# Will this change to a Trainium2 kernel pass its check?

The kernel runs 3 model parts in a row (tinystar, lstm, stablelm) on the 8 cores of one Trainium2 chip. It is written with Tile and Bass and kept as a source tree under src/, which a build step joins into one file. The check builds it, runs it in the instruction-level simulator with the race detector on, and compares the outputs with a reference. The source before the change passes.

## The change

~~~diff
--- a/src/common/arena.py
+++ b/src/common/arena.py
@@ -6,9 +6,9 @@
     "act": (17 * KB, 47616),
     "ring": (17 * KB + 47616, 63 * KB),
     "raw": (80 * KB + 47616, 16 * KB),
-    "keys": (96 * KB + 47616, 64 * KB),
+    "keys": (96 * KB + 47616, 64 * KB + 128),
 }
-END = 160 * KB + 47616
+END = 160 * KB + 47616 + 128
 class Region:
     def __init__(self, arena, name, start, size):
         self.arena, self.name, self.at, self.end = arena, name, start, start + size
--- a/src/common/consts.py
+++ b/src/common/consts.py
@@ -9,8 +9,8 @@
         self.ones = region.take("ones", [1, 2 * P], BF16)
         self.core = region.take("core_col", [P, 1], F32)
         self.minus_half = region.take("minus_half", [P, 1], F32)
+        ident32 = self.ident32 = region.take("ident32", [P, P], F32)
         scratch = arena.region("ring")
-        ident32 = scratch.take("ident32", [P, P], F32)
         count = scratch.take("count8", [P, 8], F32)
         self.pid = nc.partition_id()
         self.spark = region.take("spark", [P, 1], F32)
--- a/src/duet.py
+++ b/src/duet.py
@@ -41,12 +41,12 @@
         low, high = (0, 1), (2, 3)
         return (
             (self.pump(2), self.second_drive, self.own_inputs(0), self.by_step(2), self.by_step(3), self.drive(1, low), self.turn(4)),
-            (self.pump(2), self.own_inputs(1), self.drive(1, high), self.turn(4)),
-            (self.pump(2), self.project(0), self.first_rows, self.by_step(4), self.by_step(5), self.drive(2, low)),
-            (self.pump(2), self.own_inputs(2), self.drive(2, high), self.statistics, self.turn(3)),
-            (self.pump(2), self.by_step(6), self.by_step(7), self.drive(3, low), self.turned),
-            (self.pump(2), self.own_inputs(3), self.drive(3, high), self.qkv(0), self.turn(2)),
-            (self.pump(2), self.project(1), self.qkv(1)),
+            (self.pump(2), self.own_inputs(1), self.drive(1, high), self.turn(5)),
+            (self.pump(2), self.project(0), self.first_rows, self.by_step(4), self.by_step(5), self.drive(2, low), self.turn(3)),
+            (self.pump(2), self.own_inputs(2), self.drive(2, high), self.statistics, self.turn(5)),
+            (self.pump(2), self.by_step(6), self.by_step(7), self.drive(3, low), self.turned, self.turn(3)),
+            (self.pump(2), self.own_inputs(3), self.drive(3, high), self.qkv(0), self.turn(5)),
+            (self.pump(2), self.project(1), self.qkv(1), self.turn(4)),
             (self.pump(2), self.project(2), self.qkv(2), self.rotate),
         )
     def sends(self):
@@ -60,11 +60,9 @@
         self.outputs = outputs
         lanes, arena, c, ls, sl = self.lanes, self.arena, self.c, self.ls, self.sl
         start.turned(lanes, arena, c, ls, x, self.exchange)
-        with Section(lanes, "wait") as s:
-            self.keys.turn(s, 4)
         start.start_state(lanes, arena, c, ls)
         for n, (pieces, sends) in enumerate(zip(self.pieces(), self.sends())):
-            steps.run(lanes, arena, c, ls, n, self.exchange, self.turn(5), pieces, sends)
+            steps.run(lanes, arena, c, ls, n, self.exchange, self.turn(3), pieces, sends)
             if n == 3:
                 norm.power(lanes, c, sl, self.exchange.cc.last_trigger)
         with Section(lanes, "queries") as s:
--- a/src/schedule.py
+++ b/src/schedule.py
@@ -17,7 +17,7 @@
 SENDS = 2 + STEPS + STEPS + 1 + 1 + STEPS // 2 + 2 + 2
 def all_loads(ins, c, ts, ls, sl):
     first, second = tinystar_load.loads(ins, ts, 0), tinystar_load.loads(ins, ts, 1)
-    halves = stablelm_load.cache(sl.keys, ins["stablelm_k_past"], 2)
+    halves = stablelm_load.cache(sl.raw, ins["stablelm_k_past"], 2)
     keys = [halves[i:i + 2] for i in range(0, len(halves), 2)]
     values = stablelm_load.cache(sl.values, ins["stablelm_v_past"], 2)
     w_q, w_k, w_v, w_o = stablelm_load.weights(ins, sl)
@@ -37,7 +37,7 @@
     outputs = Outputs(nc, outs, c.pid)
     stream = Stream(lanes)
     stream.add(all_loads(ins, c, ts, ls, sl))
-    keys = Keys(arena, c, sl)
+    keys = Keys(sl)
     buffers = [*(t[:] for t in (*ts.kvall, *ls.xt, *ls.state, sl.x, *sl.mixall, *sl.y2all)), *outputs.buffers()]
     vectors = lanes.dma("sl_vectors")
     with Exchange(tc, SENDS, buffers) as exchange:
@@ -47,7 +47,7 @@
         def before_last():
             with Section(lanes, "sl_columns") as s:
                 stablelm_load.columns(s, arena, c, sl, 4)
-        tinystar.run(lanes, arena, c, ts, stream, exchange, ins, between, before_last, keys)
+        tinystar.run(lanes, arena, c, ts, stream, exchange, ins, between, before_last)
         Duet(lanes, arena, c, ls, sl, keys, stream, exchange).run(ts.x, outputs)
     for half in range(2):
         outputs.store_last(sl.y2all[half], half)
--- a/src/stablelm/attend.py
+++ b/src/stablelm/attend.py
@@ -5,7 +5,7 @@
 class Decode:
     def __init__(self, s, arena, c, p):
         self.s, self.nc, self.arena, self.c, self.p = s, s.lanes.nc, arena, c, p
-        self.scored, self.turned, self.weighed, self.spreads, self.mixed, self.taken = ({} for _ in range(6))
+        self.scored, self.rowed, self.turned, self.weighed, self.spreads, self.mixed, self.taken = ({} for _ in range(7))
     def prepare(self):
         s, p = self.s, self.p
         for px in p.px:
@@ -13,40 +13,37 @@
         s.done(s.dve, *p.px)
     def scores(self, g):
         s, nc, p = self.s, self.nc, self.p
-        ps = self.arena.bank(g)
+        ps = self.arena.bank(g)[:, 0:P].rearrange("p (h b) -> p h b", b=PER)
         for keys in p.keys[2 * g:2 * g + 2]:
             s.claim(s.pe, ("turned", keys.name))
         for b in range(g * PER, (g + 1) * PER):
             keys = p.keys[b // CHUNK]
-            for pair in range(2):
-                at = (2 * (b % PER) + pair) * 8
-                last = nc.tensor.matmul(ps[:, at:at + 8], lhsT=keys[:, b % CHUNK, pair * P:(pair + 1) * P], rhs=p.qx[:, :, b],
-                                        start=at == 0, stop=at == 504, skip_group_check=True)
+            for t in range(2):
+                last = nc.tensor.matmul(ps[:, :, b % PER], lhsT=keys[:, b % CHUNK, :, t], rhs=p.qx[:, t, :, b], start=b % PER + t == 0,
+                                        stop=b % PER + t == PER, skip_group_check=True)
         self.scored[g] = s.pe.mark(last)
         s.done(s.pe, p.qx, self.arena.pairs[g // 2], *p.keys[2 * g:2 * g + 2])
+    def turned_scores(self, g):
+        return self.arena.bank(g)[:, P:2 * P]
     def rows(self, g):
-        s, nc, p = self.s, self.nc, self.p
-        src = self.arena.bank(g).rearrange("p (b r h s) -> p h r s b", r=2, h=HEADS, s=2)
-        out = p.quarters[:, g, :].rearrange("p (r s b) -> p r s b", r=2, s=2)
-        for h, lane in enumerate((s.act, s.dve, s.act, s.dve)):
-            rows = slice(h * PER, (h + 1) * PER)
-            moves.copy_after(s, lane, out[rows], src[rows, h], (s.pe, self.scored[g]))
-            s.done(lane, p.quarters, self.arena.pairs[g // 2])
-        s.dve.wait(s.act, s.act.n)
-        s.dve.wait_self()
-        s.dve.mark(nc.vector.transpose(p.turned[:, g, :], p.quarters[:, g, :]))
+        s, p = self.s, self.p
+        n = moves.copy_after(s, s.act, p.scores[:, g, :], self.arena.bank(g)[:, 0:P], (s.pe, self.scored[g]))
+        s.pe.wait(s.act, n)
+        self.rowed[g] = s.pe.mark(self.nc.tensor.transpose(self.turned_scores(g), p.scores[:, g, :], self.c.ident32[:]))
+        s.done(s.act, p.scores, self.arena.pairs[g // 2])
+        s.done(s.pe, p.scores, self.c.ident32)
     def top(self, g):
         s, nc, p = self.s, self.nc, self.p
         base = p.stat[:, 1, g:g + 1]
-        s.dve.wait_self()
-        s.dve.mark(nc.vector.reduce_max(base, p.turned[:, g, :], axis=Axis.X))
+        s.dve.wait(s.pe, self.rowed[g])
+        s.dve.mark(nc.vector.reduce_max(base, self.turned_scores(g), axis=Axis.X))
         s.dve.wait_self()
         self.turned[g] = s.dve.mark(nc.vector.tensor_scalar(base, base, p.stat[:, 0, g:g + 1], -SCALE, Alu.max, Alu.mult))
     def weigh(self, g):
         s, nc, p = self.s, self.nc, self.p
         col = lambda i: p.stat[:, i, g:g + 1]
         s.act.wait(s.dve, self.turned[g])
-        s.act.mark(nc.scalar.activation(p.weights[:, g, :], p.turned[:, g, :], Act.Exp, bias=col(1), scale=SCALE, accum_out=col(3)))
+        s.act.mark(nc.scalar.activation(p.weights[:, g, :], self.turned_scores(g), Act.Exp, bias=col(1), scale=SCALE, accum_out=col(3)))
         self.weighed[g] = s.act.mark(nc.scalar.activation(col(2), col(0), Act.Exp, bias=col(1), scale=SCALE))
     def spread(self, g):
         s, nc, p = self.s, self.nc, self.p
@@ -69,8 +66,8 @@
             if h == 0:
                 lane.wait(s.dve, s.dve.n)
             self.spreads.setdefault(g, {})[lane] = moves.copy(s, lane, out[rows, h], src[rows])
-        s.done(s.act, p.turned, p.stat, p.weights, p.back, p.px[g])
-        s.done(s.dve, p.turned, p.stat, p.weights, p.back, p.px[g])
+        s.done(s.act, p.stat, p.weights, p.back, p.px[g])
+        s.done(s.dve, p.stat, p.weights, p.back, p.px[g])
     def mix(self, g):
         s, nc, p = self.s, self.nc, self.p
         s.claim(s.pe, 4 + g)
--- a/src/stablelm/heads.py
+++ b/src/stablelm/heads.py
@@ -48,9 +48,7 @@
     s.dve.mark(nc.vector.tensor_tensor(k, q, k, Alu.mult))
     s.dve.wait_self()
     s.dve.mark(nc.vector.tensor_reduce(p.stat[:, 7, :], k.rearrange("p (h e) -> p h e", e=E), axis=Axis.X, op=Alu.add))
-    s.act.wait(s.dve, n)
-    for t in range(2):
-        moves.copy(s, s.act, p.qd[:, :, t * E:(t + 1) * E], q.rearrange("p (h e) -> p h e", e=E))
+    moves.copy_after(s, s.act, p.qd[:], q, (s.dve, n))
     s.done(s.dve, p.qkv, p.rot, p.cs, p.stat)
     s.done(s.act, p.qkv, p.qd)
 def regroup(s, p, ps, values, out, picks, rows=slice(0, P)):
@@ -67,22 +65,16 @@
     s.done(s.dve, p.conv, p.place, p.stat)
     return k
 def spread(s, arena, c, p):
-    nc = s.lanes.nc
-    n = s.dve.mark(nc.vector.memset(p.qx[:], 0.0))
-    for u, lane in enumerate((s.dve, s.act)):
-        ps = arena.bank16(6 + u)
-        s.claim(s.pe, 6 + u)
-        lane.wait(s.pe, moves.turn(s, c, ps, [p.qd[:, 2 * u + i, :] for i in range(2)]))
-        lane.wait(s.dve, n)
-        src = ps[:, 0:2 * P].rearrange("p (h b) -> p h b", b=BATCH)
-        out = p.qx[:].rearrange("p (h s) b -> p s h b", s=2)
-        for t in range(2):
-            rows = slice(t * E, (t + 1) * E)
-            moves.copy(s, lane, out[rows, t, 2 * u:2 * u + 2], src[rows])
-        s.give(6 + u, lane)
+    cleared = s.dve.mark(s.lanes.nc.vector.memset(p.qx[:], 0.0))
+    ps = arena.bank16(6)[:, 0:2 * P]
+    s.claim(s.pe, 6)
+    n = moves.turn(s, c, ps, [p.qd[:, t::2] for t in range(2)])
+    for h, lane in enumerate((s.dve, s.act, s.dve, s.act)):
+        rows = slice(h * PER, (h + 1) * PER)
+        src = ps[rows].rearrange("p (t b) -> p t b", b=BATCH)
+        s.give(6, lane, moves.copy_after(s, lane, p.qx[rows, :, h, :], src, (s.pe, n), (s.dve, cleared)))
         s.done(lane, p.qx, arena.pairs[3])
-    s.claim(s.pe, 6)
-    s.dve.wait_self()
-    s.give(6, s.dve, regroup(s, p, arena.bank(6), p.stat[:, 7, :], p.stat[:, 0, :], 0))
+    s.claim(s.pe, 7)
+    s.give(7, s.dve, regroup(s, p, arena.bank(7), p.stat[:, 7, :], p.stat[:, 0, :], 0))
     s.done(s.pe, p.qd, c.ident, arena.pairs[3])
 
--- a/src/stablelm/keys.py
+++ b/src/stablelm/keys.py
@@ -1,29 +1,18 @@
-from src.common import moves
-from src.common.types import P
+from src.common.types import F32
 from src.stablelm.config import CHUNK
 BLOCK = 4
 class Keys:
-    def __init__(self, arena, c, p):
-        self.arena, self.c, self.p = arena, c, p
-        self.next, self.section, self.copied = 0, None, {}
-    def turn(self, s, n, lanes=None):
-        if self.section is not s:
-            self.section, self.copied = s, {}
-        lanes = lanes or (s.dve, s.act)
+    def __init__(self, p):
+        self.p, self.next = p, 0
+    def turn(self, s, n):
         for q in range(self.next, self.next + n):
-            at, ps = q * BLOCK % CHUNK, self.arena.bank16(4 + q % 2)
-            tensor = self.p.keys[q * BLOCK // CHUNK]
-            block = tensor[:, at:at + BLOCK, :].rearrange("p b n -> p (b n)")
-            lane = lanes[q % len(lanes)]
-            s.arrived(s.pe, tensor)
-            s.claim(s.pe, 4 + q % 2)
-            if q - 2 in self.copied:
-                s.pe.wait(*self.copied[q - 2])
-            k = moves.turn(s, self.c, ps, [block[:, i * P:(i + 1) * P] for i in range(8)])
-            self.copied[q] = (lane, moves.copy_after(s, lane, block, ps, (s.pe, k)))
-            s.give(4 + q % 2, *self.copied[q])
-            s.give(("turned", tensor.name), *self.copied[q])
-            s.done(s.pe, tensor, self.c.ident, self.arena.pairs[2])
-            s.done(lane, tensor, self.arena.pairs[2])
+            i, at = q * BLOCK // CHUNK, q * BLOCK % CHUNK
+            raw, keys = self.p.raw[i], self.p.keys[i]
+            s.arrived(s.dve, raw)
+            s.dve.wait_self()
+            src = raw[:, at:at + BLOCK, :].rearrange("p b n -> p (b n)").bitcast(F32)
+            out = keys[:, at:at + BLOCK].rearrange("p b n t -> p (b n t)").bitcast(F32)
+            s.give(("turned", keys.name), s.dve, s.dve.mark(s.lanes.nc.vector.transpose(out, src)))
+            s.done(s.dve, raw, keys)
         self.next += n
 
--- a/src/stablelm/plan.py
+++ b/src/stablelm/plan.py
@@ -16,7 +16,9 @@
         self.w = [arena.region("ring", skip=skip * KB).take(f"sl_w{n}", [P, KT, OWN], BF16) for n, skip in (("q", 0), ("k", 9), ("v", 54))]
         self.w_o = arena.region("ring", skip=9 * KB).take("sl_w_o", [P, KT, OWN], BF16)
         keys = arena.region("keys")
-        self.keys = [keys.take(f"sl_k{i}", [P, CHUNK, RUN], BF16) for i in range(BATCH // CHUNK)]
+        self.keys = [keys.take(f"sl_k{i}", [P, CHUNK, P, 2], BF16) for i in range(BATCH // CHUNK)]
+        keys = arena.region("keys", skip=P)
+        self.raw = [keys.take(f"sl_raw{i}", [P, CHUNK, RUN], BF16) for i in range(BATCH // CHUNK)]
         self.values = [arena.region(name, skip=skip).take(f"sl_v{i}", [P, CHUNK, RUN], BF16) for i, (name, skip) in enumerate(VALUES)]
         early = arena.region("act")
         self.x = early.take("sl_x", [P, 8, P], BF16)
@@ -28,13 +30,12 @@
         early = arena.region("act", skip=3 * KB)
         self.qkv = early.take("sl_qkv", [P, 3 * OWN], F32)
         self.rot = early.take("sl_rot", [P, 2, 8 * 2 * ROT], F32)
-        self.qd = early.take("sl_qd", [P, HEADS, P], BF16)
-        self.qx = early.take("sl_qx", [P, 8, BATCH], BF16)
+        self.qd = early.take("sl_qd", [P, OWN], BF16)
+        self.qx = early.take("sl_qx", [P, 2, HEADS, BATCH], BF16)
         self.y2all = [arena.region("act", skip=8 * KB).take(f"sl_y2all{i}", [P, 8, OWN], BF16) for i in range(2)]
         self.xn = arena.region("act", skip=43904).take("sl_xn", [P, HALF], BF16)
         late = arena.region("act", skip=12 * KB)
-        self.quarters = late.take("sl_quarters", [P, GROUPS, P], F32)
-        self.turned = late.take("sl_turned", [P, GROUPS, P], F32)
+        self.scores = late.take("sl_scores", [P, GROUPS, P], F32)
         self.back = late.take("sl_back", [P, GROUPS, P], BF16)
         self.weights = late.take("sl_weights", [P, GROUPS, P], BF16)
         self.px = [late.take(f"sl_px{g}", [P, 2, 8, PER], BF16) for g in range(GROUPS - 1)]
--- a/src/tinystar/ffn.py
+++ b/src/tinystar/ffn.py
@@ -42,21 +42,19 @@
                                                 bias=p.vec[l][:, B_UP + t:B_UP + t + 1]))
         groups.append(n)
     return groups
-def run(lanes, arena, c, p, l, cached, stream, loads):
+def run(lanes, arena, c, p, l, stream, loads):
     pairs = arena.pairs
     with Section(lanes, f"out{l}") as s:
         w_o = p.slots.take()
         residual(s, arena, c, p, l, p.mix, [w_o], 0, lambda k: None)
-        warm(s, arena, 0, c.ident[:], w_o[:, 0, 0:512], 0 if l else 7)
+        warm(s, arena, 0, c.ident[:], w_o[:, 0, 0:512], 7)
         p.slots.free(s, w_o)
         stream.pump(s, loads[0])
         norm.finish_stats(s, p, EPS)
-        s.done(s.pe, p.mix, p.rows[l], c.ones, pairs[1], *(() if l else (c.ident,)))
+        s.done(s.pe, p.mix, p.rows[l], c.ones, pairs[1], c.ident)
         s.done(s.dve, pairs[1], *p.x)
     norm.power(lanes, c, p)
     with Section(lanes, f"ffn{l}") as s:
-        if l:
-            cached.turn(s, 3, (s.act,))
         tiles = normed(s, arena, c, p, l, G_M, B_M)
         s.done(s.dve, p.mv, p.xn)
         ups = [p.slots.take() for _ in range(4)]
@@ -66,6 +64,7 @@
         stream.pump(s, loads[1])
         downs = [p.slots.take() for _ in range(4)]
         residual(s, arena, c, p, l, p.hid, downs, D, lambda k: s.pe.wait(s.act, groups[k // 4]))
+        warm(s, arena, 0, c.ident[:], downs[3][:, 0, 0:512], 0 if l else 7)
         p.slots.free(s, *downs)
         s.done(s.pe, p.hid, p.rows[l], pairs[1], c.ident, c.ones)
         norm.finish_stats(s, p, EPS)
--- a/src/tinystar/layers.py
+++ b/src/tinystar/layers.py
@@ -1,9 +1,9 @@
 from src.tinystar import attend, ffn, project, start
 from src.tinystar.config import E, LAYERS
-def run(lanes, arena, c, p, stream, exchange, ins, between, before_last, keys):
+def run(lanes, arena, c, p, stream, exchange, ins, between, before_last):
     gap, vectors = start.run(lanes, arena, c, p, stream, ins)
     for l in range(LAYERS):
-        project.run(lanes, arena, c, p, l, keys)
+        project.run(lanes, arena, c, p, l)
         exchange.gather(p.kvall[l][:], p.kv[:])
         if l == 0:
             start.later(lanes, arena, c, p, ins, gap, vectors)
@@ -14,5 +14,5 @@
             between()
         else:
             before_last()
-        ffn.run(lanes, arena, c, p, l, keys, stream, ((1, 8), (1, 12))[l])
+        ffn.run(lanes, arena, c, p, l, stream, ((1, 8), (1, 12))[l])
 
--- a/src/tinystar/project.py
+++ b/src/tinystar/project.py
@@ -50,18 +50,14 @@
     s.done(s.pe, p.ht, *arena.pairs[1:])
     s.done(s.dve, p.qt, p.vec[l])
     s.done(s.act, p.qt, p.vec[l])
-def run(lanes, arena, c, p, l, cached):
+def run(lanes, arena, c, p, l):
     norm.power(lanes, c, p)
     with Section(lanes, f"project{l}") as s:
-        if l:
-            cached.turn(s, 3, (s.act,))
         tiles = normed(s, arena, c, p, l, G_A, B_A)
         s.done(s.dve, p.mv, p.xn, *p.x)
         keys_values(s, arena, p, l, tiles)
         s.done(s.pe, p.xn, c.ident)
         queries(s, arena, p, l, p.slots.take(), tiles)
-        if l:
-            cached.turn(s, 4)
         s.done(s.dve, p.ht, p.rstd)
         s.done(s.act, p.ht)
 
~~~

## Review

The change moves the key cache to new raw tiles that overlap the turned tiles in the region keys. Which files make up src/, so that the placement and ordering code can be opened?

~~~text
$ wc -l src/*
    1 src/NAME
  206 src/build.py
   38 src/common/arena.py
   33 src/common/consts.py
   17 src/common/exchange.py
   15 src/common/moves.py
   29 src/common/norm.py
   67 src/common/order.py
   42 src/common/stream.py
    6 src/common/types.py
    7 src/common/warm.py
  111 src/duet.py
   60 src/lstm/cell.py
    8 src/lstm/config.py
   18 src/lstm/load.py
   31 src/lstm/plan.py
   32 src/lstm/project.py
   41 src/lstm/start.py
   25 src/lstm/steps.py
    9 src/main.py
   25 src/outputs.py
   53 src/schedule.py
  123 src/stablelm/attend.py
   10 src/stablelm/config.py
   87 src/stablelm/heads.py
   28 src/stablelm/keys.py
   41 src/stablelm/load.py
   15 src/stablelm/output.py
   50 src/stablelm/plan.py
  168 src/tinystar/attend.py
   14 src/tinystar/config.py
   72 src/tinystar/ffn.py
   17 src/tinystar/layers.py
   45 src/tinystar/load.py
   39 src/tinystar/plan.py
   66 src/tinystar/project.py
   57 src/tinystar/start.py
 1706 total
~~~

The listing answers which files exist: 37 files, with placement in src/common/arena.py and ordering likely in src/common/order.py. How does arena.py place the regions and banks?

~~~text
$ cat -n src/common/arena.py | sed -n '1,38p'
1	from src.common.types import BF16, F32, P, U8
2	KB = 1024
3	SIZES = {F32: 4, BF16: 2, U8: 1}
4	REGIONS = {
5	    "const": (0, 17 * KB),
6	    "act": (17 * KB, 47616),
7	    "ring": (17 * KB + 47616, 63 * KB),
8	    "raw": (80 * KB + 47616, 16 * KB),
9	    "keys": (96 * KB + 47616, 64 * KB),
10	}
11	END = 160 * KB + 47616
12	class Region:
13	    def __init__(self, arena, name, start, size):
14	        self.arena, self.name, self.at, self.end = arena, name, start, start + size
15	    def take(self, name, shape, dtype):
16	        size = SIZES[dtype]
17	        for n in shape[1:]:
18	            size *= n
19	        at = self.at
20	        self.at += -(-size // 32) * 32
21	        assert self.at <= self.end, f"{name} ends {self.at - self.end} bytes behind region {self.name}"
22	        return self.arena.place(name, shape, dtype, at)
23	class Arena:
24	    def __init__(self, nc):
25	        self.nc = nc
26	        self.base = -(-nc.sbuf_base // 32) * 32
27	        self.slab = nc.alloc_sbuf_tensor("arena", [P, END + 32], U8)
28	        self.pairs = [nc.alloc_psum_tensor(f"banks{2 * i}{2 * i + 1}", [P, 1024], F32) for i in range(4)]
29	    def place(self, name, shape, dtype, at):
30	        return self.nc.alloc_sbuf_tensor_at(name, list(shape), dtype, offset=self.base + at)
31	    def region(self, name, skip=0):
32	        start, size = REGIONS[name]
33	        return Region(self, name, start + skip, size - skip)
34	    def bank(self, i, n=1):
35	        first = i % 2 * 512
36	        return self.pairs[i // 2][:, first:first + 512 * n]
37	    def bank16(self, i, n=1):
38	        return self.bank(i, n).bitcast(BF16)
~~~

The listing gives src/common/order.py 67 lines. How do claim, give, arrived, wait, wait_self, mark and done in order.py make or skip a wait?

~~~text
$ cat -n src/common/order.py | sed -n '1,67p'
1	class Lane:
2	    def __init__(self, engine, sem):
3	        self.engine, self.sem, self.n, self.seen = engine, sem, 0, {}
4	    def mark(self, inst, by=1):
5	        inst.then_inc(self.sem, by)
6	        self.n += by
7	        return self.n
8	    def wait(self, other, n):
9	        if n > self.seen.get(other, 0):
10	            self.engine.wait_ge(other.sem, n)
11	            self.seen[other] = n
12	    def wait_self(self):
13	        self.wait(self, self.n)
14	class Lanes:
15	    def __init__(self, tc):
16	        nc = tc.nc
17	        self.tc, self.nc = tc, nc
18	        self.pe = Lane(nc.tensor, tc.alloc_semaphore("lane_pe"))
19	        self.act = Lane(nc.scalar, tc.alloc_semaphore("lane_act"))
20	        self.dve = Lane(nc.vector, tc.alloc_semaphore("lane_dve"))
21	        self.pool = Lane(nc.gpsimd, tc.alloc_semaphore("lane_pool"))
22	        self.sp = Lane(nc.sync, None)
23	        self.dmas = []
24	    def dma(self, name):
25	        lane = Lane(None, self.tc.alloc_semaphore(name))
26	        self.dmas.append(lane)
27	        return lane
28	class Section:
29	    def __init__(self, lanes, name):
30	        self.lanes, self.name, self.keys, self.credits, self.arrivals = lanes, name, {}, {}, {}
31	        self.ends, self.hands = {}, []
32	        self.pe, self.act, self.dve, self.pool, self.sp = lanes.pe, lanes.act, lanes.dve, lanes.pool, lanes.sp
33	    def _all(self):
34	        return [self.pe, self.act, self.dve, self.pool, self.sp, *self.lanes.dmas]
35	    def __enter__(self):
36	        for lane in self._all():
37	            lane.n, lane.seen = 0, {}
38	        self.guard = self.lanes.tc.tile_critical(name=self.name, done=self.keys)
39	        self.guard.__enter__()
40	        return self
41	    def done(self, lane, *tensors):
42	        self.ends.setdefault(lane, {}).update((t.name, t) for t in tensors)
43	    def hand(self, lane, *tensors, skip=0):
44	        self.hands.append((lane, lane.n + skip, tensors))
45	    def give(self, what, lane, n=None):
46	        self.credits.setdefault(what, []).append((lane, lane.n if n is None else n))
47	    def claim(self, lane, *what):
48	        for one in what:
49	            for other, n in self.credits.pop(one, ()):
50	                lane.wait(other, n)
51	    def arrived(self, lane, tensor):
52	        for dma, n in self.arrivals.get(tensor.name, ()):
53	            lane.wait(dma, n)
54	    def load(self, lane, out, in_, *tensors, engine=None, run=None):
55	        cap = {"max_dma_last_dim": run} if run else {}
56	        n = lane.mark((engine or self.lanes.nc.sync).dma_start(out=out, in_=in_, **cap), 16)
57	        if tensors:
58	            self.done(lane, *tensors)
59	        return n
60	    def __exit__(self, *args):
61	        if args[0] is None:
62	            for lane, n, tensors in self.hands:
63	                self.keys.setdefault((lane.sem, min(n, lane.n)), []).extend(t[:] for t in tensors)
64	            for lane in self._all():
65	                if lane.n:
66	                    self.keys.setdefault((lane.sem, lane.n), []).extend(t[:] for t in self.ends.get(lane, {}).values())
67	        return self.guard.__exit__(*args)
~~~

The listing gives src/stablelm/plan.py 50 lines. Which sizes and offsets do the stablelm tiles in the regions keys, act and ring have before the change?

~~~text
$ cat -n src/stablelm/plan.py | sed -n '1,50p'
1	from src.common.types import BF16, F32, P
2	from src.stablelm.config import BATCH, CHUNK, GROUPS, HALF, HEADS, KT, OWN, PER, ROT, RUN
3	KB = 1024
4	VALUES = (("ring", 18 * KB), ("ring", 27 * KB), ("ring", 36 * KB), ("ring", 45 * KB), ("raw", 0), ("ring", 0), ("ring", 54 * KB), ("raw", 8 * KB))
5	class Plan:
6	    def __init__(self, arena):
7	        const = arena.region("const", skip=14 * KB + 512)
8	        self.rows = const.take("sl_rows", [2 * KT, P], BF16)
9	        self.vec = const.take("sl_vec", [P, 2 * KT], F32)
10	        self.bias = const.take("sl_bias", [1, 3 * OWN], BF16)
11	        self.cs16 = const.take("sl_cs16", [P, 4, ROT], BF16)
12	        self.cs = const.take("sl_cs", [P, 4, ROT], F32)
13	        self.stack = const.take("sl_stack", [P, OWN // HEADS], BF16)
14	        self.place = const.take("sl_place", [P, PER], F32)
15	        self.quarter = const.take("sl_quarter", [P, GROUPS], F32)
16	        self.w = [arena.region("ring", skip=skip * KB).take(f"sl_w{n}", [P, KT, OWN], BF16) for n, skip in (("q", 0), ("k", 9), ("v", 54))]
17	        self.w_o = arena.region("ring", skip=9 * KB).take("sl_w_o", [P, KT, OWN], BF16)
18	        keys = arena.region("keys")
19	        self.keys = [keys.take(f"sl_k{i}", [P, CHUNK, RUN], BF16) for i in range(BATCH // CHUNK)]
20	        self.values = [arena.region(name, skip=skip).take(f"sl_v{i}", [P, CHUNK, RUN], BF16) for i, (name, skip) in enumerate(VALUES)]
21	        early = arena.region("act")
22	        self.x = early.take("sl_x", [P, 8, P], BF16)
23	        self.xown = early.take("sl_xown", [P, OWN], BF16)
24	        self.st = early.take("sl_st", [P, 2, 6], F32)
25	        self.mv = early.take("sl_mv", [P, 2], F32)
26	        self.rstd = early.take("sl_rstd", [P, 1], F32)
27	        self.stat = early.take("sl_stat", [P, 8, GROUPS], F32)
28	        early = arena.region("act", skip=3 * KB)
29	        self.qkv = early.take("sl_qkv", [P, 3 * OWN], F32)
30	        self.rot = early.take("sl_rot", [P, 2, 8 * 2 * ROT], F32)
31	        self.qd = early.take("sl_qd", [P, HEADS, P], BF16)
32	        self.qx = early.take("sl_qx", [P, 8, BATCH], BF16)
33	        self.y2all = [arena.region("act", skip=8 * KB).take(f"sl_y2all{i}", [P, 8, OWN], BF16) for i in range(2)]
34	        self.xn = arena.region("act", skip=43904).take("sl_xn", [P, HALF], BF16)
35	        late = arena.region("act", skip=12 * KB)
36	        self.quarters = late.take("sl_quarters", [P, GROUPS, P], F32)
37	        self.turned = late.take("sl_turned", [P, GROUPS, P], F32)
38	        self.back = late.take("sl_back", [P, GROUPS, P], BF16)
39	        self.weights = late.take("sl_weights", [P, GROUPS, P], BF16)
40	        self.px = [late.take(f"sl_px{g}", [P, 2, 8, PER], BF16) for g in range(GROUPS - 1)]
41	        self.px.append(arena.region("act", skip=43904).take("sl_px3", [P, 2, 8, PER], BF16))
42	        self.ht = arena.region("act", skip=26112).take("sl_ht", [P, KT, P], BF16)
43	        late = arena.region("act", skip=26112)
44	        self.m1 = late.take("sl_m1", [P, HEADS, P], BF16)
45	        self.mix32 = late.take("sl_mix32", [P, OWN], F32)
46	        self.mixb = late.take("sl_mixb", [P, OWN], BF16)
47	        self.mixt = [late.take(f"sl_mixt{i}", [P, 2, P // 2], BF16) for i in range(2)]
48	        self.y2 = late.take("sl_y2", [P, OWN], BF16)
49	        self.conv = late.take("sl_conv", [P, 2, P], F32)
50	        self.mixall = [late.take(f"sl_mixall{i}", [P, 8, 2, P // 2], BF16) for i in range(2)]
~~~

The lines answer placement: regions are fixed byte ranges, handed out by name with a skip, take asserts only the end of its region, END grows by 128. Lane waits count within a section; done keys hand tensors to Tile. Hazards so far: ident32 moving into const, the 128-byte skew of raw against keys, bank sharing. The question is who takes space in the region const, because ident32 grows const by 512 bytes per partition if it is F32 of 128 columns.

~~~text
$ grep -rnE 'arena\.region\(|region\.take|const\.take' src
src/tinystar/start.py:28:    gap = arena.region("act", skip=36 * 1024).take("gap", [P, 2 * P], F32)
src/tinystar/plan.py:6:        act = arena.region("act")
src/tinystar/plan.py:10:        act = arena.region("act", skip=12 * 1024)
src/tinystar/plan.py:29:        const = arena.region("const", skip=2048)
src/tinystar/plan.py:30:        self.mask = const.take("ts_mask", [P, 2 * P], BF16)
src/tinystar/plan.py:31:        late = arena.region("act", skip=43904)
src/tinystar/plan.py:34:        self.rows = [const.take(f"ts_rows{l}", [1, 2 * D], BF16) for l in range(LAYERS)]
src/tinystar/plan.py:35:        self.vrows = [const.take(f"ts_vrows{l}", [VECTORS - B_Q, P], BF16) for l in range(LAYERS)]
src/tinystar/plan.py:36:        self.vec16 = [const.take(f"ts_vec16{l}", [P, B_Q], BF16) for l in range(LAYERS)]
src/tinystar/plan.py:37:        self.vec = [const.take(f"ts_vec{l}", [P, VECTORS], F32) for l in range(LAYERS)]
src/tinystar/plan.py:38:        ring = arena.region("ring")
src/common/consts.py:7:        region = arena.region("const")
src/common/consts.py:8:        self.ident = region.take("ident", [P, P], BF16)
src/common/consts.py:9:        self.ones = region.take("ones", [1, 2 * P], BF16)
src/common/consts.py:10:        self.core = region.take("core_col", [P, 1], F32)
src/common/consts.py:11:        self.minus_half = region.take("minus_half", [P, 1], F32)
src/common/consts.py:12:        scratch = arena.region("ring")
src/common/consts.py:16:        self.spark = region.take("spark", [P, 1], F32)
src/lstm/plan.py:5:        early = arena.region("act", skip=3072)
src/lstm/plan.py:7:        act = arena.region("act", skip=12 * 1024)
src/lstm/plan.py:19:        self.y0 = arena.region("act", skip=46080).take("y0", [P, FT * P], BF16)
src/lstm/plan.py:20:        const = arena.region("const", skip=11 * 1024)
src/lstm/plan.py:21:        self.w_own = const.take("ls_w_own", [P, KT, P], BF16)
src/lstm/plan.py:22:        self.b_in = const.take("ls_b_in", [1, 4 * P], BF16)
src/lstm/plan.py:23:        self.b_own = const.take("ls_b_own", [P, 1], F32)
src/lstm/plan.py:24:        raw = arena.region("raw")
src/lstm/plan.py:27:        self.h0 = [arena.region("ring", skip=(8 + 9 * i) * 1024).take(f"ls_h0{i}", [SEQS, HID // 2], BF16) for i in range(2)]
src/lstm/plan.py:28:        late = arena.region("ring", skip=62 * 1024)
src/stablelm/plan.py:7:        const = arena.region("const", skip=14 * KB + 512)
src/stablelm/plan.py:8:        self.rows = const.take("sl_rows", [2 * KT, P], BF16)
src/stablelm/plan.py:9:        self.vec = const.take("sl_vec", [P, 2 * KT], F32)
src/stablelm/plan.py:10:        self.bias = const.take("sl_bias", [1, 3 * OWN], BF16)
src/stablelm/plan.py:11:        self.cs16 = const.take("sl_cs16", [P, 4, ROT], BF16)
src/stablelm/plan.py:12:        self.cs = const.take("sl_cs", [P, 4, ROT], F32)
src/stablelm/plan.py:13:        self.stack = const.take("sl_stack", [P, OWN // HEADS], BF16)
src/stablelm/plan.py:14:        self.place = const.take("sl_place", [P, PER], F32)
src/stablelm/plan.py:15:        self.quarter = const.take("sl_quarter", [P, GROUPS], F32)
src/stablelm/plan.py:16:        self.w = [arena.region("ring", skip=skip * KB).take(f"sl_w{n}", [P, KT, OWN], BF16) for n, skip in (("q", 0), ("k", 9), ("v", 54))]
src/stablelm/plan.py:17:        self.w_o = arena.region("ring", skip=9 * KB).take("sl_w_o", [P, KT, OWN], BF16)
src/stablelm/plan.py:18:        keys = arena.region("keys")
(49 lines in all)
~~~

Const holds 256+512+32+32+512+32 = 1376 bytes, below the 2048 of tinystar's const, if P is 128. The duet part of the change alters or adds turn calls in most steps, keeps the turn(4) of step 0's pieces, and drops the section wait. What does src/duet.py hold before the change: sections, order of pieces, and who calls turn and rotate?

~~~text
$ cat -n src/duet.py | sed -n '1,80p'
1	from src.common import norm
2	from src.common.order import Section
3	from src.common.types import Act
4	from src.lstm import cell, project, start, steps
5	from src.stablelm import attend, heads, load, output
6	class Duet:
7	    def __init__(self, lanes, arena, c, ls, sl, keys, stream, exchange):
8	        self.lanes, self.arena, self.c, self.ls, self.sl, self.stream, self.exchange = lanes, arena, c, ls, sl, stream, exchange
9	        self.keys = keys
10	        self.own = [lanes.dma(f"own{i}") for i in range(5)]
11	    def turn(self, n):
12	        return lambda s: self.keys.turn(s, n)
13	    def pump(self, n):
14	        return lambda s: self.stream.pump(s, n)
15	    def drive(self, i, quarters, step=(0, 1)):
16	        return lambda s: cell.drive(s, self.arena, self.c, self.ls, i, quarters, step)
17	    def second_drive(self, s):
18	        s.pe.wait(s.dve, s.dve.n)
19	        self.drive(0, range(4), (1,))(s)
20	    def by_step(self, n):
21	        return lambda s: s.give(("inputs", n // 2), s.dve, cell.by_step(s, s.dve, self.ls, n // 2, n % 2))
22	    def own_inputs(self, i):
23	        def piece(s):
24	            s.sp.wait(s.dve, s.dve.n)
25	            project.own_columns(s, self.c, self.ls, i, self.own[i])
26	        return piece
27	    def project(self, i):
28	        return lambda s: project.pair(s, self.arena, self.c, self.ls, i, 7)
29	    def first_rows(self, s):
30	        project.first_rows(s, self.arena, self.c, self.ls, 6)
31	    def statistics(self, s):
32	        heads.statistics(s, self.sl)
33	        load.own_input(s, self.c, self.sl, self.own[4])
34	    def turned(self, s):
35	        heads.turned(s, self.arena, self.c, self.sl)
36	    def qkv(self, part):
37	        return lambda s: heads.project(s, self.arena, self.c, self.sl, part)
38	    def rotate(self, s):
39	        heads.rotate(s, self.sl)
40	    def pieces(self):
41	        low, high = (0, 1), (2, 3)
42	        return (
43	            (self.pump(2), self.second_drive, self.own_inputs(0), self.by_step(2), self.by_step(3), self.drive(1, low), self.turn(4)),
44	            (self.pump(2), self.own_inputs(1), self.drive(1, high), self.turn(4)),
45	            (self.pump(2), self.project(0), self.first_rows, self.by_step(4), self.by_step(5), self.drive(2, low)),
46	            (self.pump(2), self.own_inputs(2), self.drive(2, high), self.statistics, self.turn(3)),
47	            (self.pump(2), self.by_step(6), self.by_step(7), self.drive(3, low), self.turned),
48	            (self.pump(2), self.own_inputs(3), self.drive(3, high), self.qkv(0), self.turn(2)),
49	            (self.pump(2), self.project(1), self.qkv(1)),
50	            (self.pump(2), self.project(2), self.qkv(2), self.rotate),
51	        )
52	    def sends(self):
53	        ls, sl, gather = self.ls, self.sl, self.exchange.gather
54	        inputs = lambda n: lambda: start.send_inputs(ls, self.exchange, n)
55	        rows = lambda i: lambda: self.outputs.rows(self.exchange, ls, i)
56	        tokens = lambda: self.outputs.tokens(self.exchange, ls)
57	        return ((inputs(4),), (inputs(5),), (lambda: gather(sl.x[:], ls.first[:]), inputs(6)), (inputs(7),), (rows(0),), (), (rows(1),),
58	                (rows(2), tokens))
59	    def run(self, x, outputs):
60	        self.outputs = outputs
61	        lanes, arena, c, ls, sl = self.lanes, self.arena, self.c, self.ls, self.sl
62	        start.turned(lanes, arena, c, ls, x, self.exchange)
63	        with Section(lanes, "wait") as s:
64	            self.keys.turn(s, 4)
65	        start.start_state(lanes, arena, c, ls)
66	        for n, (pieces, sends) in enumerate(zip(self.pieces(), self.sends())):
67	            steps.run(lanes, arena, c, ls, n, self.exchange, self.turn(5), pieces, sends)
68	            if n == 3:
69	                norm.power(lanes, c, sl, self.exchange.cc.last_trigger)
70	        with Section(lanes, "queries") as s:
71	            s.act.mark(lanes.nc.scalar.activation(c.spark[:], c.minus_half[:], Act.Exp))
72	            s.done(s.act, c.spark, c.minus_half)
73	            self.stream.pump(s, len(self.stream.loads) - self.stream.sent)
74	            heads.spread(s, self.arena, self.c, self.sl)
75	        self.decode()
76	        outputs.rows(self.exchange, ls, 3)
77	        outputs.store_tokens()
78	        for i in range(4):
79	            outputs.store_rows(i)
80	        for half in range(2):
~~~

The change uses bank(g) for scores and their transpose. How does src/stablelm/attend.py claim, give and order these banks, and where are turned, quarters and the p.stat columns read?

~~~text
$ cat -n src/stablelm/attend.py | sed -n '1,75p'
1	from src.common import moves
2	from src.common.types import P, Act, Alu, Axis
3	from src.stablelm.config import CHUNK, E, HEADS, OWN, PER, SCALE
4	from src.stablelm.heads import regroup
5	class Decode:
6	    def __init__(self, s, arena, c, p):
7	        self.s, self.nc, self.arena, self.c, self.p = s, s.lanes.nc, arena, c, p
8	        self.scored, self.turned, self.weighed, self.spreads, self.mixed, self.taken = ({} for _ in range(6))
9	    def prepare(self):
10	        s, p = self.s, self.p
11	        for px in p.px:
12	            s.dve.mark(self.nc.vector.memset(px[:], 0.0))
13	        s.done(s.dve, *p.px)
14	    def scores(self, g):
15	        s, nc, p = self.s, self.nc, self.p
16	        ps = self.arena.bank(g)
17	        for keys in p.keys[2 * g:2 * g + 2]:
18	            s.claim(s.pe, ("turned", keys.name))
19	        for b in range(g * PER, (g + 1) * PER):
20	            keys = p.keys[b // CHUNK]
21	            for pair in range(2):
22	                at = (2 * (b % PER) + pair) * 8
23	                last = nc.tensor.matmul(ps[:, at:at + 8], lhsT=keys[:, b % CHUNK, pair * P:(pair + 1) * P], rhs=p.qx[:, :, b],
24	                                        start=at == 0, stop=at == 504, skip_group_check=True)
25	        self.scored[g] = s.pe.mark(last)
26	        s.done(s.pe, p.qx, self.arena.pairs[g // 2], *p.keys[2 * g:2 * g + 2])
27	    def rows(self, g):
28	        s, nc, p = self.s, self.nc, self.p
29	        src = self.arena.bank(g).rearrange("p (b r h s) -> p h r s b", r=2, h=HEADS, s=2)
30	        out = p.quarters[:, g, :].rearrange("p (r s b) -> p r s b", r=2, s=2)
31	        for h, lane in enumerate((s.act, s.dve, s.act, s.dve)):
32	            rows = slice(h * PER, (h + 1) * PER)
33	            moves.copy_after(s, lane, out[rows], src[rows, h], (s.pe, self.scored[g]))
34	            s.done(lane, p.quarters, self.arena.pairs[g // 2])
35	        s.dve.wait(s.act, s.act.n)
36	        s.dve.wait_self()
37	        s.dve.mark(nc.vector.transpose(p.turned[:, g, :], p.quarters[:, g, :]))
38	    def top(self, g):
39	        s, nc, p = self.s, self.nc, self.p
40	        base = p.stat[:, 1, g:g + 1]
41	        s.dve.wait_self()
42	        s.dve.mark(nc.vector.reduce_max(base, p.turned[:, g, :], axis=Axis.X))
43	        s.dve.wait_self()
44	        self.turned[g] = s.dve.mark(nc.vector.tensor_scalar(base, base, p.stat[:, 0, g:g + 1], -SCALE, Alu.max, Alu.mult))
45	    def weigh(self, g):
46	        s, nc, p = self.s, self.nc, self.p
47	        col = lambda i: p.stat[:, i, g:g + 1]
48	        s.act.wait(s.dve, self.turned[g])
49	        s.act.mark(nc.scalar.activation(p.weights[:, g, :], p.turned[:, g, :], Act.Exp, bias=col(1), scale=SCALE, accum_out=col(3)))
50	        self.weighed[g] = s.act.mark(nc.scalar.activation(col(2), col(0), Act.Exp, bias=col(1), scale=SCALE))
51	    def spread(self, g):
52	        s, nc, p = self.s, self.nc, self.p
53	        col = lambda i: p.stat[:, i, g:g + 1]
54	        s.dve.wait(s.act, self.weighed[g])
55	        s.dve.mark(nc.vector.tensor_tensor(col(4), col(3), col(2), Alu.add))
56	        s.dve.wait_self()
57	        s.dve.mark(nc.vector.reciprocal(col(4), col(4)))
58	        s.dve.wait_self()
59	        s.dve.mark(nc.vector.tensor_scalar(p.weights[:, g, :], p.weights[:, g, :], col(4), None, Alu.mult))
60	        s.dve.mark(nc.vector.tensor_tensor(col(5), col(2), col(4), Alu.mult))
61	        s.dve.wait_self()
62	        s.dve.mark(nc.vector.transpose(p.back[:, g, :], p.weights[:, g, :]))
63	        s.dve.wait_self()
64	        src = p.back[:, g, :].rearrange("p (r s b) -> p r s b", r=2, s=2)
65	        out = p.px[g][:].rearrange("p r (h s) b -> p h r s b", s=2)
66	        for h in range(HEADS):
67	            lane = s.dve if h == 1 else s.act
68	            rows = slice(h * PER, (h + 1) * PER)
69	            if h == 0:
70	                lane.wait(s.dve, s.dve.n)
71	            self.spreads.setdefault(g, {})[lane] = moves.copy(s, lane, out[rows, h], src[rows])
72	        s.done(s.act, p.turned, p.stat, p.weights, p.back, p.px[g])
73	        s.done(s.dve, p.turned, p.stat, p.weights, p.back, p.px[g])
74	    def mix(self, g):
75	        s, nc, p = self.s, self.nc, self.p
~~~

Attend and duet lines show section-local credits and the piece order. How does src/common/stream.py pump loads and set arrivals?

~~~text
$ cat -n src/common/stream.py | sed -n '1,42p'
1	RING = 10
2	class Load:
3	    def __init__(self, tensor, *copies, run=None):
4	        self.tensor, self.copies, self.names, self.run = tensor, copies, [tensor.name], run
5	    def over(self, *tensors):
6	        self.names += [t.name for t in tensors]
7	        return self
8	class Slots:
9	    def __init__(self, tensors):
10	        self.tensors, self.put, self.got = tensors, 0, 0
11	    def free(self, s, *tensors):
12	        s.hand(s.pe, *tensors)
13	        for t in tensors:
14	            s.give(t.name, s.pe)
15	    def load(self, view):
16	        self.put += 1
17	        t = self.tensors[(self.put - 1) % len(self.tensors)]
18	        return Load(t, (t[:], view), run=1536)
19	    def halves(self, low, high):
20	        load = self.load(low)
21	        half = load.tensor.shape[0] // 2
22	        return Load(load.tensor, (load.tensor[0:half], low), (load.tensor[half:], high), run=1536)
23	    def take(self):
24	        self.got += 1
25	        return self.tensors[(self.got - 1) % len(self.tensors)]
26	class Stream:
27	    def __init__(self, lanes):
28	        self.lanes = lanes
29	        self.rings = [lanes.dma(f"ring{i}") for i in range(RING)]
30	        self.loads, self.sent = [], 0
31	    def add(self, loads):
32	        self.loads += loads
33	    def pump(self, s, n=1):
34	        for load in self.loads[self.sent:self.sent + n]:
35	            lane = self.rings[self.sent % RING]
36	            s.sp.wait(lane, lane.n)
37	            s.claim(s.sp, *load.names)
38	            for out, in_ in load.copies:
39	                s.load(lane, out, in_, run=load.run)
40	            s.hand(lane, load.tensor)
41	            s.arrivals.setdefault(load.tensor.name, []).append((lane, lane.n))
42	            self.sent += 1
~~~

The new transpose assumes that the partition bands of raw are heads. How does cache in src/stablelm/load.py lay the key cache out over partitions and columns?

~~~text
$ cat -n src/stablelm/load.py | sed -n '1,41p'
1	import concourse.bass as bass
2	from src.common.stream import Load
3	from src.common.types import P, Alu
4	from src.stablelm.config import CHUNK, E, GROUPS, KT, OWN, PER
5	def small(s, ins, p, lane):
6	    for n, name in enumerate(("stablelm_g_a", "stablelm_b_a")):
7	        s.load(lane, p.rows[n * KT:(n + 1) * KT, :], ins[name].rearrange("(r p) -> r p", p=P))
8	    for n, name in enumerate(("stablelm_b_q", "stablelm_b_k", "stablelm_b_v")):
9	        s.load(lane, p.bias[:, n * OWN:(n + 1) * OWN], ins[name].rearrange("(o n) -> o n", o=1))
10	    for n, name in enumerate(("stablelm_cos", "stablelm_cos", "stablelm_sin", "stablelm_sin")):
11	        s.load(lane, p.cs16[:, n, :], ins[name][0:1, :].partition_broadcast(P).rearrange("p o n -> p (o n)"))
12	    s.done(lane, p.rows, p.bias, p.cs16)
13	def columns(s, arena, c, p, bank):
14	    nc, n = s.lanes.nc, 2 * KT
15	    ps = arena.bank16(bank)[:, 0:n]
16	    k = s.pe.mark(nc.tensor.transpose(ps, p.rows[:], c.ident[0:n, 0:n]))
17	    s.dve.mark(nc.vector.tensor_copy(p.cs[:], p.cs16[:]))
18	    for h in range(2):
19	        rows = slice(h * E, (h + 1) * E)
20	        s.dve.mark(nc.vector.tensor_copy(p.stack[rows, :], c.ident[rows, rows]))
21	    s.dve.mark(nc.vector.memset(p.quarter[:], 0.0))
22	    s.dve.wait_self()
23	    s.dve.mark(nc.vector.tensor_scalar(p.cs[:, 2, :], p.cs[:, 2, :], -1.0, None, Alu.mult))
24	    for g in range(GROUPS):
25	        rows = slice(g * PER, (g + 1) * PER)
26	        s.dve.mark(nc.vector.tensor_copy(p.place[rows, :], c.ident[rows, rows]))
27	        s.dve.mark(nc.vector.memset(p.quarter[rows, g:g + 1], 1.0))
28	    s.dve.wait(s.pe, k)
29	    s.dve.mark(nc.vector.tensor_copy(p.vec[:], ps))
30	    s.done(s.pe, p.rows, arena.pairs[bank // 2])
31	    s.done(s.dve, p.vec, p.cs, p.cs16, p.stack, p.place, p.quarter, c.ident, arena.pairs[bank // 2])
32	def cache(tensors, src, parts=1):
33	    n = CHUNK // parts
34	    view = lambda b: src[b:b + n].rearrange("b h (hi lo) e -> (h hi) b (lo e)", lo=4)
35	    return [Load(t, (t[:, k * n:(k + 1) * n, :], view(CHUNK * i + k * n)), run=512) for i, t in enumerate(tensors) for k in range(parts)]
36	def weights(ins, p):
37	    view = lambda name: ins["stablelm_w_" + name].rearrange("(k p) n -> p k n", p=P)
38	    return [Load(t, (t[:], view(name))) for t, name in zip((*p.w, p.w_o), "qkvo")]
39	def own_input(s, c, p, lane):
40	    src = p.x[:].rearrange("b (q r) n -> b q (r n)", r=2)[:, bass.ds(c.pid % 4, 1), :]
41	    s.load(lane, p.xown[:], src.rearrange("b q n -> b (q n)"), p.xown, p.x)
~~~

The new scores transpose leaves results in bank(g) until weigh. What does the rest of src/stablelm/attend.py write into which banks after scores, and what does it claim first?

~~~text
$ cat -n src/stablelm/attend.py | sed -n '74,123p'
74	    def mix(self, g):
75	        s, nc, p = self.s, self.nc, self.p
76	        s.claim(s.pe, 4 + g)
77	        for lane, n in self.spreads[g].items():
78	            s.pe.wait(lane, n)
79	        ps = self.arena.bank(4 + g)[:, 0:8 * PER]
80	        for b in range(g * PER, (g + 1) * PER):
81	            values, at = p.values[b // CHUNK], b % PER * 8
82	            s.arrived(s.pe, values)
83	            for pair in range(2):
84	                last = nc.tensor.matmul(ps[:, at:at + 8], lhsT=values[:, b % CHUNK, pair * P:(pair + 1) * P], rhs=p.px[g][:, pair, :, b % PER],
85	                                        start=at == 0 and pair == 0, stop=b % PER == PER - 1 and pair == 1, skip_group_check=True)
86	        self.mixed[g] = s.pe.mark(last)
87	        s.done(s.pe, p.px[g], self.arena.pairs[2 + g // 2], *p.values[2 * g:2 * g + 2])
88	    def take(self, g):
89	        s, p = self.s, self.p
90	        src = self.arena.bank(4 + g)[:, 0:8 * PER].rearrange("p (b h s) -> p s h b", h=HEADS, s=2)
91	        counts = []
92	        for t, lane in enumerate((s.act, s.dve)):
93	            rows = slice(t * E, (t + 1) * E)
94	            counts.append((lane, moves.copy_after(s, lane, p.m1[rows, :, g * PER:(g + 1) * PER], src[rows, t], (s.pe, self.mixed[g]))))
95	            s.done(lane, p.m1, self.arena.pairs[2 + g // 2])
96	        self.taken[g] = counts
97	    def new_weights(self, half):
98	        rows = slice(half * 64, half * 64 + 64)
99	        self.s.dve.wait_self()
100	        self.regrouped = regroup(self.s, self.p, self.arena.bank(2 + half), self.p.stat[:, 5, :], self.p.stat[:, 6, :], half, rows)
101	    def finish(self, half):
102	        s, nc, p = self.s, self.nc, self.p
103	        rows = slice(half * 64, half * 64 + 64)
104	        for lane, n in (*self.taken[2 * half], *self.taken[2 * half + 1]):
105	            s.pe.wait(lane, n)
106	        ps = self.arena.bank(half)[rows, 0:OWN]
107	        for h in range(HEADS):
108	            last = nc.tensor.matmul(ps[:, h * E:(h + 1) * E], lhsT=p.m1[:, h, rows], rhs=p.stack[:], start=h == 0, stop=h == 3, skip_group_check=True)
109	        n = s.pe.mark(last)
110	        heads = lambda t: t.rearrange("p (h e) -> p h e", e=E)
111	        new = heads(p.qkv[rows, 2 * OWN:])
112	        s.dve.wait_self()
113	        s.dve.mark(nc.vector.tensor_tensor(heads(p.mix32[rows, :]), new, p.stat[rows, 6, :].unsqueeze(2).to_broadcast([64, HEADS, E]), Alu.mult))
114	        s.dve.wait_self()
115	        s.dve.wait(s.pe, n)
116	        n = s.dve.mark(nc.vector.tensor_tensor(p.mixb[rows, :], p.mix32[rows, :], ps, Alu.add))
117	        s.pe.wait(s.dve, n)
118	        out = self.arena.bank16(2 + half)[:, 0:P]
119	        n = moves.turn(s, self.c, out, [p.mixb[rows, u * P:(u + 1) * P] for u in range(2)], rows)
120	        moves.copy_after(s, s.dve, p.mixt[half][:].rearrange("p u b -> p (u b)"), out, (s.pe, n))
121	        s.done(s.pe, p.m1, p.stack, p.mixb, self.c.ident, *self.arena.pairs[0:2])
122	        s.hand(s.dve, p.mixt[half])
123	        s.done(s.dve, p.mix32, p.mixb, p.stat, p.qkv, *self.arena.pairs[0:2])
~~~

The pieces of Duet run inside steps.run, whose seventh argument is the turn callback. When is that callback called, and in which section do the pieces stand?

~~~text
$ cat -n src/lstm/steps.py | sed -n '1,25p'
1	from src.common.order import Section
2	from src.lstm import cell
3	def run(lanes, arena, c, p, n, exchange, wait, pieces, after):
4	    i, t = divmod(n, 2)
5	    with Section(lanes, f"step{n}") as s:
6	        if n == 0:
7	            state = p.h0t
8	            first, ready = cell.back(s, arena, p, 0, 0, state)
9	            wait(s)
10	            ready, _ = (cell.by_step(s, s.dve, p, 0, k) for k in range(2))
11	            s.pe.wait(s.dve, ready)
12	            cell.drive(s, arena, c, p, 0, range(4), (0,))
13	            first = ready = s.pe.n
14	            s.done(s.pe, state)
15	        else:
16	            state = p.state[(n - 1) // 2]
17	            first, ready = cell.back(s, arena, p, i, t, state[:, (n - 1) % 2])
18	            s.hand(s.pe, state)
19	        cell.advance(s, arena, p, i, t, ready)
20	        s.sp.wait(s.pe, first)
21	        for piece in pieces:
22	            piece(s)
23	    exchange.gather(p.state[i][:, t], p.send[t][:])
24	    for piece in after:
25	        piece()
~~~

The order of the decode calls is still open; the first 80 lines of src/duet.py do not show it. In which order do scores, rows, top, weigh, spread and mix run there?

~~~text
$ cat -n src/duet.py | sed -n '75,111p'
75	        self.decode()
76	        outputs.rows(self.exchange, ls, 3)
77	        outputs.store_tokens()
78	        for i in range(4):
79	            outputs.store_rows(i)
80	        for half in range(2):
81	            self.exchange.gather(sl.mixall[half][:].rearrange("p r u b -> p r (u b)"), sl.mixt[half][:].rearrange("p u b -> p (u b)"))
82	        for half in range(2):
83	            output.run(lanes, arena, sl, half)
84	            rows = slice(half * 64, half * 64 + 64)
85	            self.exchange.gather(sl.y2all[half][rows], sl.y2[rows])
86	    def decode(self):
87	        with Section(self.lanes, "decode") as s:
88	            d = attend.Decode(s, self.arena, self.c, self.sl)
89	            d.prepare()
90	            for g in range(4):
91	                d.scores(g)
92	            for g in range(4):
93	                d.rows(g)
94	                d.top(g)
95	                d.weigh(g)
96	                if g:
97	                    d.spread(g - 1)
98	            d.spread(3)
99	            d.mix(0)
100	            d.mix(1)
101	            self.project(3)(s)
102	            d.mix(2)
103	            d.new_weights(0)
104	            d.new_weights(1)
105	            d.take(0)
106	            d.take(1)
107	            d.finish(0)
108	            d.mix(3)
109	            d.take(2)
110	            d.take(3)
111	            d.finish(1)
~~~

The lines settle the decode order: scores 0 to 3, then rows, top, weigh, spread per group; banks 2 and 3 are next written by new_weights. Turn totals are 3+29 = 32 blocks. No line read decides how the simulator treats a transpose whose input and output overlap. Does the changed kernel pass?

## Verdict

1. Keys were transposed in place by the PE through banks 4 and 5; now DVE transposes F32 pairs from sl_raw, placed 128 bytes above sl_k. Block q writes the 128 bytes that block q-1 read last; wait_self orders this within a section, and done keys hand raw and keys to Tile. arrived and the stream's hand cover the loads. How the simulator handles overlap inside one transpose stayed open; the writes fall 128 bytes behind the reads.
2. Layout: cache puts (h, hi) on partitions. After the transpose partitions are (h, e//2) with parity t, matching qd[:, t::2], qx and the scores. Key position becomes (lo, hi), as in the old turned tile.
3. Turns: 3 in step0 plus 29 in the pieces make 32; the running total after each step (7, 12, 15, 20, 23, 28, 32, 32) stays at or below the old one (23, 27, 27, 30, 30, 32, 32, 32), so no raw tile is needed sooner than before.
4. Banks 0 to 3 hold turned scores until weigh. new_weights follows spread(3), which waits for weighed[3]; finish waits for taken.
5. ident32 in const: 256+512+32+32+512+32 = 1376 bytes, below 2048. The keys region grew by the skew.
6. The overlap in step 1 weighs most, and likely comes out safe.

Forecast: passes.

## The check

~~~text
tile_stack_tinystar_lstm_stablelm.py: 35 modules, 1508 lines
Relative error of output 0 in the simulator: 4.513e-03
Relative error of output 1 in the simulator: 4.832e-03
Relative error of output 2 in the simulator: 5.940e-03
1 passed
~~~

## What the pass rests on

The check passed with relative errors of at most 5.940e-03, so the raw and key tiles overlap safely in the passing version. The choice on which this rests is the side of the 128-byte skew. Does the check fail when raw lies below the keys instead of above them?

In src/stablelm/plan.py sl_raw starts 128 bytes above sl_k, so the DVE transpose of each block writes behind its reads: block q overwrites the 128 bytes that block q-1 already read. With the two offsets exchanged, block q writes 128 bytes past its own source, over the first 128 bytes of raw block q+1, before that block is read. The next transpose in src/stablelm/keys.py should then read bytes last written through sl_k, and no wait can repair it.

~~~diff
--- a/src/stablelm/plan.py
+++ b/src/stablelm/plan.py
@@ -15,10 +15,10 @@
         self.quarter = const.take("sl_quarter", [P, GROUPS], F32)
         self.w = [arena.region("ring", skip=skip * KB).take(f"sl_w{n}", [P, KT, OWN], BF16) for n, skip in (("q", 0), ("k", 9), ("v", 54))]
         self.w_o = arena.region("ring", skip=9 * KB).take("sl_w_o", [P, KT, OWN], BF16)
-        keys = arena.region("keys")
+        keys = arena.region("keys", skip=P)
         self.keys = [keys.take(f"sl_k{i}", [P, CHUNK, P, 2], BF16) for i in range(BATCH // CHUNK)]
-        keys = arena.region("keys", skip=P)
-        self.raw = [keys.take(f"sl_raw{i}", [P, CHUNK, RUN], BF16) for i in range(BATCH // CHUNK)]
+        below = arena.region("keys")
+        self.raw = [below.take(f"sl_raw{i}", [P, CHUNK, RUN], BF16) for i in range(BATCH // CHUNK)]
         self.values = [arena.region(name, skip=skip).take(f"sl_v{i}", [P, CHUNK, RUN], BF16) for i, (name, skip) in enumerate(VALUES)]
         early = arena.region("act")
         self.x = early.take("sl_x", [P, 8, P], BF16)
~~~

Bad read: the build likely goes through, and the simulator should stop at the second key transpose in step0, where sl_raw0 is read after sl_k0 wrote 128 of its bytes, with the message of potentially conflicting tensors.

~~~text
tile_stack_tinystar_lstm_stablelm.py: 35 modules, 1508 lines
RuntimeError: this transposing instruction writes a block's results over that block's input or a later one's, which is refused. Write the output to bytes that the input does not cover.
RuntimeError: this transposing instruction writes a block's results over that block's input or a later one's, which is refused. Write the output to bytes that the input does not cover.
RuntimeError: this transposing instruction writes a block's results over that block's input or a later one's, which is refused. Write the output to bytes that the input does not cover.
RuntimeError: this transposing instruction writes a block's results over that block's input or a later one's, which is refused. Write the output to bytes that the input does not cover.
RuntimeError: this transposing instruction writes a block's results over that block's input or a later one's, which is refused. Write the output to bytes that the input does not cover.
RuntimeError: this transposing instruction writes a block's results over that block's input or a later one's, which is refused. Write the output to bytes that the input does not cover.
RuntimeError: this transposing instruction writes a block's results over that block's input or a later one's, which is refused. Write the output to bytes that the input does not cover.
RuntimeError: this transposing instruction writes a block's results over that block's input or a later one's, which is refused. Write the output to bytes that the input does not cover.
E   concourse.bass_interp.WorkerFailure: Worker process crashed during simulation: 1 (exit code 1), 2 (exit code 1), 3 (exit code 1), 4 (exit code 1), 5 (exit code 1), 6 (exit code 1), 7 (exit code 1), 8 (exit code 1)
E   Worker 1 raised RuntimeError: this transposing instruction writes a block's results over that block's input or a later one's, which is refused. Write the output to bytes that the input does not cover.
E   ant_traceback:   File "test_sim_stack_tinystar_lstm_stablelm.py", line 1161, in test_tile_stack_tinystar_lstm_stablelm
E       _rtest()
E     File "test_sim_stack_tinystar_lstm_stablelm.py", line 867, in test_tile_stack_tinystar_lstm_stablelm
E       _ret = tile_stack_tinystar_lstm_stablelm_kernel(tc, ins, outs)
E     File "src/main.py:9, in tile_stack_tinystar_lstm_stablelm_kernel
E       schedule__run(tc, ins, outs)
E     File "src/schedule.py:51, in schedule__run
E       duet__Duet(lanes, arena, c, ls, sl, keys, stream, exchange).run(ts.x, outputs)
E     File "src/duet.py:65, in run
E       lstm_steps__run(lanes, arena, c, ls, n, self.exchange, self.turn(3), pieces, sends)
E     File "src/lstm/steps.py:9, in lstm_steps__run
E       wait(s)
E     File "src/duet.py:12, in <lambda>
E       return lambda s: self.keys.turn(s, n)
E     File "src/stablelm/keys.py:15, in turn
E       s.give(("turned", keys.name), s.dve, s.dve.mark(s.lanes.nc.vector.transpose(out, src)))
E   I-2047: DVE StreamTranspose wait:S[lane_dve]>=141 out=[dt.float32@timed_kernel/sl_k0_189_set:[[2048, 128], [1, 512]]] in=[dt.float32@timed_kernel/sl_raw0_197_set:[[2048, 128], [1, 512]]]  update:S[lane_dve]++1 layer=timed_kernel
E   caused by RuntimeError: in instruction I-2047: OpDebugInfo(OpDebugInfoData { op_name: None, tensorizer_id: None, filename: Some("tile_stack_tinystar_lstm_stablelm.py"), lineno: Some(897), bass_funcname: Some("stablelm_keys__Keys.turn"), kernel_name: Some("test_tile_stack_tinystar_lstm_stablelm:timed_kernel"), 
E   (The other workers' errors are in this exception's `raised`, and on stderr.)
1 failed
~~~

## Why

The change passes with src/stablelm/plan.py placing sl_raw 128 bytes above sl_k, so each DVE transpose in src/stablelm/keys.py writes 128 bytes behind its input. With the two offsets exchanged, the run stopped in step0 at a transpose from sl_raw0 to sl_k0. This bears out the side of the skew; the runs do not isolate its size, wait_self or arrived.

The forecast of the try slipped in expecting a later transpose to read bytes last written through sl_k0. The simulator refused the transposing instruction itself, for writing a block's results over that block's input or a later one's.

In these runs the key transpose whose output began 128 bytes above its input failed, while the one whose output began 128 bytes below it held.

Read before the verdict: src/common/arena.py:1-38, src/common/order.py:1-67, src/stablelm/plan.py:1-50, src/duet.py:1-80, src/stablelm/attend.py:1-75, src/common/stream.py:1-42, src/stablelm/load.py:1-41, src/stablelm/attend.py:74-123, src/lstm/steps.py:1-25, src/duet.py:75-111.
